# Will this change to a Trainium2 kernel pass its check?

The kernel runs 3 model parts in a row (pythia1b, helium, granmoe) on the 8 cores of one Trainium2 chip. It is written with Tile and Bass and kept as a source tree under src/, which a build step joins into one file. The check builds it, runs it in the instruction-level simulator with the race detector on, and compares the outputs with a reference. The source before the change passes.

## The change

~~~diff
--- a/src/common/exchange.py
+++ b/src/common/exchange.py
@@ -47,6 +47,7 @@
 def all_sent(k):
     for name in k.ports:
         k.hold(k.pool, sent(k, name))
+    k.pool.wait_ge(k.beacon_sent, len(k.beacons))
 def _engines(rank):
     return ALL_ENGINES if rank < CORES // 2 else 8
 def arrival(k, name):
@@ -67,4 +68,25 @@
     _send(k, name, every, mine, after, repeat="R p f -> S p R f")
 def row_transfer(piece, rows):
     return lambda rank: rows[:, rank * OWN : (rank + 1) * OWN], piece
+def beacon(k, name, *after):
+    sems = [k.tc.alloc_semaphore(f"beacon_{name}_{r}") for r in range(CORES)]
+    if not hasattr(k, "beacons"):
+        k.beacons, k.beacon_sent = [], k.tc.alloc_semaphore("beacon_sent")
+    k.beacons.append(sems)
+    for arm in k.pool.switch_core_id(n=NODE_CORES):
+        rank = arm.logical % CORES
+        root = PhysicalAddress.from_phys(logical_to_physical_core_id(arm.logical - rank))
+        mask = get_dma_mask_from_physical(arm.pa.phys, root.phys)
+        mask &= -mask
+        for mark in after:
+            k.pool.wait_ge(mark.sem, mark.value)
+        k.pool.remote_sem_update(sems[rank], k.beacon_sent, root.pnc, root.rid, mask)
+        if rank:
+            for r in range(CORES):
+                k.pool.sem_inc(sems[r], 1)
+def record(k, *which):
+    for sems in [k.beacons[w] for w in which]:
+        for r in (4, 0, 1, 5, 2, 6, 3, 7):
+            k.sp.wait_ge(sems[r], 1)
+            k.done("sp", k.sp.nop())
 
--- a/src/granmoe/body.py
+++ b/src/granmoe/body.py
@@ -1,3 +1,4 @@
+from src.common import exchange
 from src.common.fold import to_rows
 from src.common.kit import take
 from src.common.shapes import LATE
@@ -11,6 +12,7 @@
     k.act.preload_act_table_set("natural_log_exp_and_others")
     late, lane_0 = second.down_late(k, (0, 1, 2, 3)), h_finish.fold_on_dve(k, 0)
     squared = project.inputs(k, 6)
+    exchange.beacon(k, "xready", k.x_ready)
     take(lane_1)
     h_body.send_lane(k, 1)
     project.root(k, 7, squared)
@@ -19,6 +21,7 @@
     project.keep(k, 5, projected)
     scored = attend.scores(k, 4)
     powers = attend.powers(k, 4, attend.top(k, 4, scored))
+    exchange.beacon(k, "scored", scored)
     take(late)
     k.late_parts = k.now("act")
     take(lane_0)
--- a/src/schedule.py
+++ b/src/schedule.py
@@ -19,6 +19,7 @@
         layer_three(k)
         section.finish("x w_v w_q w_k h_a h_m", k.up_done)
         section.finish("w_gate h_up_lo h_up_hi", k.gate_up_done)
+        exchange.record(k, 0, 1, 2, 3)
         store.rows_landed(k, section, "rows_b", sent(k, "part_h1"))
         section.finish("rows_early", k.piece_early)
         section.finish("rows_h0 rows_h1", *k.pieces_h)
@@ -27,6 +28,8 @@
         with k.open(rows) as section:
             store.rows_landed(k, section, rows)
         out(k)
+    with k.open("dbg", ends=("sp",)):
+        exchange.record(k, 4)
     with k.open("final"):
         g_finish.fold(k, 1)
         exchange.all_sent(k)
@@ -71,16 +74,19 @@
     jobs = [row_transfer(k.a["piece_b"][:, n, :], k.a["rows_b"][:, n]) for n in range(2)]
     exchange.to_root(k, [exchange.Job("rows_b", jobs, (*k.pieces_b, gated))])
     exchange.gather(k, "x", k.a["send_x"], k.a["recv_x"], k.shared, gated)
+    exchange.beacon(k, "xsend")
     h_body.early_rows(k)
     take(h_body.down_lane(k, 0))
     h_body.send_lane(k, 0)
     exchange.to_root(k, [exchange.Job("rows_early", [row_transfer(k.a["piece_early"], k.a["rows_early"])], (k.piece_early,))])
     prepare.sort_values(k)
 def layer_three(k):
+    exchange.beacon(k, "arrx", arrival(k, "x"))
     lane_1 = h_body.down_lane(k, 1)
     take(lane_1, 2)
     g_body.decode(k, lane_1)
     second.send_late(k, k.late_parts, arrival(k, "gated"))
+    exchange.beacon(k, "late")
     g_body.late_rows(k)
     z = exchange.Job("z", [(lambda rank: k.a["recv_z"][:, rank, :], k.a["g_part"])], (k.part_z,), from_root=False)
     rows = [exchange.Job(f"rows_h{n}", [row_transfer(k.a["piece_h"][:, n, :], k.a[f"rows_h{n}"])], (k.pieces_h[n],)) for n in range(2)]
~~~

## Review

The change adds beacons, a remote semaphore update plus local increments on pool, and records that make sp wait on them. This read asks how src/common/exchange.py defines sent, arrival and the existing semaphore counts next to the new functions.

~~~text
$ cat -n src/common/exchange.py | sed -n '1,75p'
1	from typing import NamedTuple
2	from concourse.libnrt import PhysicalAddress
3	from concourse.replica_groups import get_dma_mask_from_physical, logical_to_physical_core_id
4	from src.common.order import Mark
5	from src.common.shapes import CORES, OWN
6	NODE_CORES, ALL_ENGINES = 128, 16
7	class Port:
8	    def __init__(self, k, name):
9	        self.arrived, self.sent = (k.tc.alloc_semaphore(f"{kind}_{name}") for kind in ("arrived", "sent"))
10	        self.total, self.own = 0, k.pool.remote_dma_broadcast_local_sem_inc
11	def _open(k, name, after):
12	    port = k.ports[name] = Port(k, name)
13	    k.hold(k.pool, *after)
14	    return port
15	def _send(k, name, out, in_, after, **pattern):
16	    port = _open(k, name, after)
17	    inst = k.pool.remote_dma_broadcast_einops(out, in_, port.arrived, port.sent, **pattern)
18	    port.total = inst.ins.remote_sem_inc()
19	class Job(NamedTuple):
20	    name: str
21	    transfers: list
22	    after: tuple
23	    from_root: bool = True
24	def to_root(k, jobs):
25	    ports = [Port(k, job.name) for job in jobs]
26	    for port, job in zip(ports, jobs):
27	        senders = range(0 if job.from_root else 1, CORES)
28	        port.total, port.own = sum(_engines(r) for r in senders) * len(job.transfers), ALL_ENGINES * len(job.transfers)
29	        k.ports[job.name] = port
30	    for arm in k.pool.switch_core_id(n=NODE_CORES):
31	        rank = arm.logical % CORES
32	        root = PhysicalAddress.from_phys(logical_to_physical_core_id(arm.logical - rank))
33	        mask = get_dma_mask_from_physical(arm.pa.phys, root.phys)
34	        assert mask.bit_count() == _engines(rank)
35	        for port, job in zip(ports, jobs):
36	            for mark in job.after:
37	                k.pool.wait_ge(mark.sem, mark.value)
38	            sent = 0
39	            if rank or job.from_root:
40	                for to, source in job.transfers:
41	                    k.pool.remote_dma(to(rank), source, port.arrived, port.sent, root.pnc, root.rid, mask)
42	                    sent += _engines(rank)
43	            if rank:
44	                k.pool.sem_inc(port.arrived, port.total)
45	            if sent < port.own:
46	                k.pool.sem_inc(port.sent, port.own - sent)
47	def all_sent(k):
48	    for name in k.ports:
49	        k.hold(k.pool, sent(k, name))
50	def _engines(rank):
51	    return ALL_ENGINES if rank < CORES // 2 else 8
52	def arrival(k, name):
53	    return Mark(k.ports[name].arrived, k.ports[name].total, None)
54	def sent(k, name):
55	    return Mark(k.ports[name].sent, k.ports[name].own, None)
56	def signal(k, name, *after):
57	    port = _open(k, name, after)
58	    inst = k.pool.remote_sem_update_broadcast(port.arrived, port.sent)
59	    port.total = inst.ins.remote_sem_inc()
60	def scatter(k, name, send, recv, *after):
61	    _send(k, name, recv, send, after, rearrange="R p S t -> S p R t")
62	def lane_of(ap, lane):
63	    return ap.rearrange("p (i j) t -> p j i t", j=2)[:, lane]
64	def both_lanes(ap):
65	    return ap.rearrange("p (i j) t -> p i (j t)", j=2)
66	def gather(k, name, mine, every, *after):
67	    _send(k, name, every, mine, after, repeat="R p f -> S p R f")
68	def row_transfer(piece, rows):
69	    return lambda rank: rows[:, rank * OWN : (rank + 1) * OWN], piece
~~~

The lines showed ports built from two semaphores each, with counts kept in total and own, and to_root using the same per-rank switch the beacon copies. This read asks where src/schedule.py places the records and which sections and calls precede them.

~~~text
$ cat -n src/schedule.py | sed -n '1,80p'
1	from src.common import consts, exchange, store, vectors
2	from src.common.exchange import arrival, row_transfer, sent
3	from src.common.kit import take
4	from src.granmoe import body as g_body
5	from src.granmoe import finish as g_finish
6	from src.granmoe import load as g_load
7	from src.granmoe import prepare
8	from src.granmoe import project
9	from src.helium import body as h_body
10	from src.helium import load as h_load
11	from src.pythia1b import load, prompt, second
12	def run(k):
13	    with k.open("constants", ends=("pool",)):
14	        consts.emit(k)
15	        prepare.constants(k)
16	    with k.open("stack") as section:
17	        layer_one(k)
18	        layer_two(k)
19	        layer_three(k)
20	        section.finish("x w_v w_q w_k h_a h_m", k.up_done)
21	        section.finish("w_gate h_up_lo h_up_hi", k.gate_up_done)
22	        store.rows_landed(k, section, "rows_b", sent(k, "part_h1"))
23	        section.finish("rows_early", k.piece_early)
24	        section.finish("rows_h0 rows_h1", *k.pieces_h)
25	    store.prompt_b(k)
26	    for rows, out in (("rows_early", store.prompt_early), ("rows_h0", store.helium_0), ("rows_h1", store.helium_1), ("rows_late", store.prompt_late)):
27	        with k.open(rows) as section:
28	            store.rows_landed(k, section, rows)
29	        out(k)
30	    with k.open("final"):
31	        g_finish.fold(k, 1)
32	        exchange.all_sent(k)
33	    store.decoded(k)
34	def layer_one(k):
35	    for sp_half, act_half in zip(load.prompt(k, 0), load.prompt(k, 1)):
36	        k.stream.load(k.sp, *sp_half)
37	        k.stream.load(k.act, *act_half)
38	    vectors.load_gains(k)
39	    vectors.load_small(k)
40	    out, narrow, gate = load.out(k), g_load.projections(k), h_load.gate(k)
41	    k.stream.feed(load.projections(k) + load.up(k) + out[:4])
42	    vectors.load_own(k)
43	    k.stream.feed([narrow[0], out[4], narrow[1]])
44	    prompt.front(k)
45	    prompt.projections(k)
46	    past = g_load.past(k, "k_past", "k_past")
47	    k.stream.feed([gate[0], narrow[2], gate[1], *past, *gate[2:], *h_load.up_low(k)], k.k_filled)
48	    prompt.attention_and_up(k)
49	    k.hold(k.pool, k.softmax_done)
50	    project.clear(k)
51	    second.up_first_half(k)
52	    k.stream.feed(h_load.up_high(k), k.up_done)
53	    second.down_second_half(k)
54	    second.turn_keys(k)
55	    k.folded_b = [second.gather_half_b(k, lane) for lane in range(2)][-1]
56	    prepare.repeat_keys(k)
57	    rest = h_load.down(k) + g_load.past(k, "v_past", "v_stage") + g_load.output(k)
58	    k.stream.feed(rest, arrival(k, "y1"), sent(k, "y1"), k.keys_read)
59	    second.down_early(k, range(0, 16, 2))
60	    second.send_early(k)
61	    prepare.load_library(k)
62	    h_body.squares(k, 0)
63	    h_body.squares(k, 1)
64	def layer_two(k):
65	    h_body.inputs(k)
66	    h_body.gate_and_up(k)
67	    exchange.signal(k, "gated", k.gate_up_done)
68	    prepare.clear_parts(k)
69	    h_body.down_first(k)
70	    gated = arrival(k, "gated")
71	    jobs = [row_transfer(k.a["piece_b"][:, n, :], k.a["rows_b"][:, n]) for n in range(2)]
72	    exchange.to_root(k, [exchange.Job("rows_b", jobs, (*k.pieces_b, gated))])
73	    exchange.gather(k, "x", k.a["send_x"], k.a["recv_x"], k.shared, gated)
74	    h_body.early_rows(k)
75	    take(h_body.down_lane(k, 0))
76	    h_body.send_lane(k, 0)
77	    exchange.to_root(k, [exchange.Job("rows_early", [row_transfer(k.a["piece_early"], k.a["rows_early"])], (k.piece_early,))])
78	    prepare.sort_values(k)
79	def layer_three(k):
80	    lane_1 = h_body.down_lane(k, 1)
~~~

With the diff, the lines showed that the records of beacons 0 to 3 are traced in stack before rows_landed of rows_b, and the record of beacon 4 in dbg, after the rows. They did not show the body that beacons xready and scored sit in. This read asks how src/granmoe/body.py orders decode, and which instructions stand on either side of the two beacons there.

~~~text
$ cat -n src/granmoe/body.py | sed -n '1,70p'
1	from src.common.fold import to_rows
2	from src.common.kit import take
3	from src.common.shapes import LATE
4	from src.granmoe import attend, finish, project
5	from src.helium import body as h_body
6	from src.helium import finish as h_finish
7	from src.pythia1b import finish as p_finish
8	from src.pythia1b import second
9	FILL = 2
10	def decode(k, lane_1):
11	    k.act.preload_act_table_set("natural_log_exp_and_others")
12	    late, lane_0 = second.down_late(k, (0, 1, 2, 3)), h_finish.fold_on_dve(k, 0)
13	    squared = project.inputs(k, 6)
14	    take(lane_1)
15	    h_body.send_lane(k, 1)
16	    project.root(k, 7, squared)
17	    projected = project.products(k, 5)
18	    take(late, FILL)
19	    project.keep(k, 5, projected)
20	    scored = attend.scores(k, 4)
21	    powers = attend.powers(k, 4, attend.top(k, 4, scored))
22	    take(late)
23	    k.late_parts = k.now("act")
24	    take(lane_0)
25	    folded = h_finish.fold(k, 1, 0)
26	    attend.sums(k, (6, 7), powers)
27	    halves = [(slice(96 * n, 96 * n + 96), k.a["piece_h"][:, n, :]) for n in range(2)]
28	    k.pieces_h = to_rows(k, k.a["own_h"], halves, 2, ("act", "dve"), folded, k.folded_h)
29	    mixed = attend.mix(k, 5)
30	    k.part_z = attend.output(k, 4, mixed)
31	    finish.residual(k, 6)
32	def late_rows(k):
33	    folded = p_finish.fold_late(k, 5)
34	    (k.piece_late,) = to_rows(k, k.a["own_late"], [(slice(0, LATE), k.a["piece_late"])], 7, ("act",), folded)
~~~

In call order the beacons are xsend, arrx, xready, scored, late. This read asks how Mark, hold and Section.finish turn into waits in src/common/order.py.

~~~text
$ cat -n src/common/order.py | sed -n '1,80p'
1	from typing import NamedTuple
2	ENGINES = ("pe", "act", "dve", "pool", "sp")
3	class Mark(NamedTuple):
4	    sem: object
5	    value: int
6	    section: str | None
7	class Count:
8	    def __init__(self, k, name, step=1):
9	        self.k, self.sem, self.step, self.value = k, k.tc.alloc_semaphore(name), step, 0
10	    def mark(self, inst):
11	        inst.then_inc(self.sem, self.step)
12	        self.value += self.step
13	        return self.now()
14	    def now(self):
15	        return Mark(self.sem, self.value, self.k.section.name)
16	class Bank:
17	    def __init__(self, number):
18	        self.number, self.free = number, ()
19	class Section:
20	    def __init__(self, k, name, ends):
21	        self.k, self.name, self.ends, self.finished = k, name, ends, {}
22	    def finish(self, names, *marks):
23	        for name in names.split():
24	            self.finished[name] = marks
25	    def __enter__(self):
26	        k = self.k
27	        assert k.section is None
28	        k.section, k.seen = self, {}
29	        for count in k.all_counts():
30	            count.value = 0
31	        for bank in k.banks:
32	            bank.free = ()
33	        k.a.touched.clear()
34	        k.loaded.clear()
35	        self.done = {}
36	        k.tc.no_sync_barrier()
37	        self.critical = k.tc.tile_critical(name=self.name, done=self.done)
38	        self.critical.__enter__()
39	        return self
40	    def __exit__(self, kind, value, trace):
41	        k = self.k
42	        if kind is None:
43	            self.list_done()
44	        k.section = None
45	        stop = self.critical.__exit__(kind, value, trace)
46	        if kind is None:
47	            k.tc.no_sync_barrier()
48	        return stop
49	    def list_done(self):
50	        k = self.k
51	        ends = [k.counts[name].now() for name in self.ends if k.counts[name].value]
52	        lists = {(m.sem, m.value): [] for marks in self.finished.values() for m in marks}
53	        free = {f"bank{b.number}": b.free for b in k.banks}
54	        for name in sorted(k.a.touched):
55	            marks = self.finished.get(name) or free.get(name) or ends
56	            for mark in marks:
57	                assert mark.section == self.name, f"{name}: finished at a mark of section {mark.section}"
58	                lists.setdefault((mark.sem, mark.value), []).append(k.a.whole(name))
59	        for c in k.all_counts():
60	            if c.value:
61	                lists.setdefault((c.sem, c.value), [])
62	        self.done.update(lists)
63	def hold(k, engine, marks):
64	    for mark in marks:
65	        if mark is None:
66	            continue
67	        assert mark.section in (None, k.section.name), f"a mark of section {mark.section} is waited for in {k.section.name}"
68	        key = (id(engine), id(mark.sem))
69	        if k.seen.get(key, 0) < mark.value:
70	            engine.wait_ge(mark.sem, mark.value)
71	            k.seen[key] = mark.value
~~~

The helpers k.open, k.hold, k.done and k.now are used by the diff but no printed line defines them. This read of src/common/kit.py asks what k.open does with ends, which counters k.done can advance, and whether sp has one.

~~~text
$ cat -n src/common/kit.py | sed -n '1,60p'
1	from itertools import islice
2	from concourse import mybir
3	from src.common.order import ENGINES, Bank, Count, Section, hold
4	from src.common.stream import Stream
5	ALU = mybir.AluOpType
6	ACT = mybir.ActivationFunctionType
7	class Kit:
8	    def __init__(self, tc, arena, ins, outs):
9	        self.tc, self.nc, self.a, self.ins, self.outs = tc, tc.nc, arena, ins, outs
10	        self.pe, self.act, self.dve = tc.nc.tensor, tc.nc.scalar, tc.nc.vector
11	        self.pool, self.sp = tc.nc.gpsimd, tc.nc.sync
12	        self.counts = {name: Count(self, "count_" + name) for name in ENGINES}
13	        self.banks = [Bank(b) for b in range(8)]
14	        self.section, self.seen = None, {}
15	        self.stream = Stream(self)
16	        self.small = {name: Count(self, "small_" + name, step=16) for name in ("gains", "trig", "biases", "rest")}
17	        self.loaded, self.ports, self.squared = {}, {}, ()
18	    def all_counts(self):
19	        return [*self.counts.values(), *self.stream.slots, *self.small.values()]
20	    def open(self, name, ends=("pe", "act", "dve")):
21	        return Section(self, name, ends)
22	    def hold(self, engine, *marks):
23	        hold(self, engine, marks)
24	    def done(self, engine, inst):
25	        return self.counts[engine].mark(inst)
26	    def settle(self, engine, inst):
27	        mark = self.done(engine, inst)
28	        self.hold(getattr(self, engine), mark)
29	        return mark
30	    def now(self, engine):
31	        return self.counts[engine].now()
32	    def bank(self, number):
33	        self.hold(self.pe, *self.banks[number].free)
34	        self.banks[number].free = ()
35	    def release(self, number, *marks):
36	        self.banks[number].free += marks
37	def take(steps, n=99):
38	    for _ in islice(steps, n):
39	        pass
~~~

The lines read so far did not show what k.x_ready and the result of attend.scores are. This search asks where x_ready, scores and the other users of sp or pool waits stand in src.

~~~text
$ grep -rnE 'x_ready|def scores|return k\.(now|done)|k\.sp\b|"sp"|wait_ge' src
src/schedule.py:36:        k.stream.load(k.sp, *sp_half)
src/common/stream.py:18:            self.load(self.k.sp, name, out, in_, *after)
src/common/order.py:2:ENGINES = ("pe", "act", "dve", "pool", "sp")
src/common/order.py:70:            engine.wait_ge(mark.sem, mark.value)
src/common/vectors.py:22:        k.small["trig"].mark(k.sp.dma_start(out=k.a["trig_raw"][:, n], in_=v))
src/common/vectors.py:24:        k.small["biases"].mark(k.sp.dma_start(out=out, in_=in_))
src/common/vectors.py:26:        k.small["biases"].mark(k.sp.dma_start(out=k.a["row_trig"][:, n, :], in_=k.ins["granmoe_" + name][:, :]))
src/common/vectors.py:28:    rank = k.sp.partition_id()
src/common/vectors.py:31:    k.small["rest"].mark(k.sp.dma_start(out=k.a["x_own"], in_=own))
src/common/fold.py:6:    return k.done("pe", last)
src/common/exchange.py:37:                k.pool.wait_ge(mark.sem, mark.value)
src/common/store.py:5:    k.hold(k.sp, arrival(k, rows), *more)
src/common/store.py:6:    k.sp.clobber_nop([k.sp.lower_ap(k.a[rows])])
src/common/store.py:7:    section.finish(rows, k.done("sp", k.sp.nop()))
src/common/store.py:9:    k.sp.dma_start(out=out, in_=rows, cond=k.is_root)
src/common/store.py:22:        (k.sp, k.act)[i % 2].dma_start(out=k.outs[2][:, 256 * i : 256 * i + 256], in_=k.a["g_out"][PADDED * i : PADDED * i + SEQS, :])
src/common/norms.py:8:    return k.done("dve", k.dve.bn_aggr(moments, stats))
src/common/norms.py:11:    return k.done("act", k.act.activation(out, out, ACT.Exp, scale=-0.5))
src/common/norms.py:16:    return k.done("act", k.act.activation(junk, rows, ACT.Square, bias=sums[:, 1:2], accum_out=sums[:, 2:3]))
src/pythia1b/norm.py:7:    return k.done("dve", k.dve.tensor_scalar(x, x, mean, root, op, ALU.mult))
src/pythia1b/spread.py:16:    return k.done("pe", last)
src/pythia1b/mlp.py:16:    return k.done("pe", last)
src/pythia1b/rope.py:6:    return k.done("pe", k.pe.matmul(k.a.f32(bank, 64, T), k.a["turn"], k.a[name][0:64, 0, :], start=True, stop=True))
src/pythia1b/rope.py:14:    return k.done("dve", k.dve.tensor_tensor(v, tmp[:, 0, :], tmp[:, 1, :], ALU.add))
src/pythia1b/finish.py:21:    return k.done("pe", inst)
src/pythia1b/attend.py:6:def scores(k, n, bank):
src/pythia1b/attend.py:13:    return k.done("pe", k.pe.matmul(out[:, n * P : keys], k.a["ident"], k.a["causal"], start=False, stop=True))
src/pythia1b/attend.py:29:    return k.done("dve", k.dve.tensor_scalar(p, p, total[:, 1:2], None, ALU.mult))
src/granmoe/project.py:22:    k.x_ready = k.done("dve", k.dve.tensor_copy(x, out.rearrange("p (d t) -> p d t", t=SEQS)))
src/granmoe/project.py:23:    k.release(bank, k.x_ready)
src/granmoe/project.py:24:    k.hold(k.dve, k.x_ready)
src/granmoe/project.py:25:    return k.done("dve", k.dve.tensor_tensor(k.a["g_sq"], x, x, ALU.mult))
src/granmoe/project.py:40:    k.hold(k.pe, k.x_ready)
src/granmoe/project.py:45:    return k.done("pe", last)
src/granmoe/attend.py:7:def scores(k, bank):
src/granmoe/attend.py:18:    return k.done("pe", last)
src/granmoe/attend.py:24:    return k.done("pool", k.pool.partition_all_reduce(top[:, 1, :], top[:, 0, :], P, bass_isa.ReduceOp.max))
src/granmoe/attend.py:32:    return k.done("act", k.act.activation(k.a["g_p"], diff, ACT.Exp, scale=SCORE_SCALE))
src/granmoe/attend.py:66:    return k.done("dve", k.dve.tensor_tensor(mixed, tmp[:, 2, :], tmp[:, 0, :], ALU.mult))
src/helium/down.py:14:    return k.done("pe", last)
(42 lines in all)
~~~

hold refuses a mark of another section, marks without a section excepted, and k.x_ready is a dve mark of src/granmoe/project.py line 22. Hazards so far: beacon_sent reached by unequal increments, section clears, pool blocking. The beacon uses remote_sem_update, which no printed line defines. This search asks where lib describes the engine mask and the local increment of such an update.

~~~text
$ grep -rnE 'remote_sem_update|RemoteSemUpdate|dma_engine_mask|local_sem_inc' lib/concourse
(library or docs, not printed)
~~~

The earlier search in src gave lines 7, 18, 24, 32 and 66 of src/granmoe/attend.py, with def scores at line 7. This read asks what pool runs between scores and the scored beacon, and on which marks it waits.

~~~text
$ cat -n src/granmoe/attend.py | sed -n '1,70p'
1	from concourse import bass_isa, mybir
2	from src.common.kit import ACT, ALU
3	from src.common.shapes import P
4	from src.granmoe.config import LANES, NEW, PADDED, PAIRS, ROWS, SCORE_SCALE, SEQS
5	def rows_of(lane):
6	    return ROWS if lane < LANES - 1 else NEW + 1
7	def scores(k, bank):
8	    k.bank(bank)
9	    k.hold(k.pe, k.q_ready)
10	    out = k.a.f32(bank, P, LANES, 48)
11	    for lane in range(LANES):
12	        if lane == LANES - 1:
13	            k.hold(k.pe, k.key_ready)
14	        for pair in range(PAIRS):
15	            q = k.a["g_q"][:, pair, :, :].rearrange("p a g -> p (a g)")
16	            keys = k.a["keys_t"][:, pair, ROWS * lane : ROWS * lane + P]
17	            last = k.pe.matmul(out[:, lane, 4 * pair : 4 * pair + 4], keys, q, start=True, stop=True)
18	    return k.done("pe", last)
19	def top(k, bank, scored):
20	    out, top = k.a.f32(bank, P, LANES, 48), k.a["g_top"]
21	    k.hold(k.dve, scored)
22	    over_lanes = k.dve.tensor_reduce(top[:, 0, :], out.rearrange("p l n -> p n l"), axis=mybir.AxisListType.X, op=ALU.max)
23	    k.hold(k.pool, k.done("dve", over_lanes))
24	    return k.done("pool", k.pool.partition_all_reduce(top[:, 1, :], top[:, 0, :], P, bass_isa.ReduceOp.max))
25	def powers(k, bank, found):
26	    out, diff = k.a.f32(bank, P, LANES, 48), k.a["g_diff"]
27	    k.hold(k.dve, found)
28	    every = k.a["g_top"][:, 1, :].unsqueeze(1).broadcast_to([P, LANES, 48])
29	    subtracted = k.done("dve", k.dve.tensor_tensor(diff, out, every, ALU.subtract))
30	    k.release(bank, subtracted)
31	    k.hold(k.act, subtracted)
32	    return k.done("act", k.act.activation(k.a["g_p"], diff, ACT.Exp, scale=SCORE_SCALE))
33	def sums(k, banks, powers):
34	    for bank in banks:
35	        k.bank(bank)
36	    k.hold(k.pe, powers)
37	    p, total, new = k.a["g_p"], k.a.f32(banks[0], P, 48), k.a.f32(banks[1], P, 48)
38	    for lane in range(LANES):
39	        rows = rows_of(lane)
40	        last = k.pe.matmul(total, k.a["ones"][:rows, :], p[:rows, lane, :], start=lane == 0, stop=lane == LANES - 1)
41	    summed = k.done("pe", last)
42	    weighed = k.done("pe", k.pe.matmul(new, k.a["pick_new"], p[: NEW + 1, LANES - 1, :], start=True, stop=True))
43	    tmp = k.a["g_tmp"]
44	    k.hold(k.dve, summed)
45	    k.settle("dve", k.dve.reciprocal(tmp[:, 0, :], total))
46	    k.dve.tensor_tensor(tmp[:, 0, :], tmp[:, 0, :], k.a["parity"].rearrange("p r a g -> p (r a g)"), ALU.mult)
47	    k.hold(k.dve, weighed)
48	    v = k.a["g_v"].unsqueeze(2).broadcast_to([P, SEQS, 2])
49	    both = k.dve.tensor_tensor(tmp[:, 1, :].rearrange("p (t g) -> p t g", g=2), new.rearrange("p (t g) -> p t g", g=2), v, ALU.mult)
50	    ready = k.done("dve", both)
51	    for bank in banks:
52	        k.release(bank, ready)
53	def mix(k, bank):
54	    k.bank(bank)
55	    k.hold(k.pe, k.values_made)
56	    out, p = k.a.f32(bank, P, 48), k.a["g_p"]
57	    for pair in range(PAIRS):
58	        for lane in range(LANES):
59	            v, weights = k.a["v_past"][:, lane, P * pair : P * (pair + 1)], p[:ROWS, lane, 4 * pair : 4 * pair + 4]
60	            last = k.pe.matmul(out[:, 4 * pair : 4 * pair + 4], v, weights, start=lane == 0, stop=lane == LANES - 1)
61	    tmp = k.a["g_tmp"]
62	    k.hold(k.dve, k.done("pe", last), k.now("dve"))
63	    added = k.settle("dve", k.dve.tensor_tensor(tmp[:, 2, :], tmp[:, 1, :], out, ALU.add))
64	    k.release(bank, added)
65	    mixed = k.a["g_mix"][:, :PAIRS].rearrange("p r a g -> p (r a g)")
66	    return k.done("dve", k.dve.tensor_tensor(mixed, tmp[:, 2, :], tmp[:, 0, :], ALU.mult))
67	def output(k, bank, mixed):
68	    k.bank(bank)
69	    k.hold(k.pe, mixed, *k.stream.marks("g_wo"))
70	    out = k.a.f32(bank, P, 256)
~~~

The lines so far did not show all the pool instructions. This search asks for each line in src that uses k.pool, or the strings that put work on pool.

~~~text
$ grep -rnE 'k\.pool|"pool"|gpsimd' src
src/schedule.py:13:    with k.open("constants", ends=("pool",)):
src/schedule.py:49:    k.hold(k.pool, k.softmax_done)
src/common/kit.py:11:        self.pool, self.sp = tc.nc.gpsimd, tc.nc.sync
src/common/order.py:2:ENGINES = ("pe", "act", "dve", "pool", "sp")
src/common/consts.py:17:    return k.pool.affine_select(out=ap, in_=ap, pattern=[[-step, ap.shape[-1]]], base=-shift, channel_multiplier=1, compare_op=OPS.not_equal, fill=value)
src/common/consts.py:19:    pool, a = k.pool, k.a
src/common/consts.py:20:    k.settle("pool", pool.memset(a["ident"], 0.0))
src/common/consts.py:25:    k.settle("pool", pool.memset(a["causal"], 0.0))
src/common/consts.py:28:    k.settle("pool", pool.memset(a["turn"], 0.0))
src/common/consts.py:29:    k.settle("pool", diagonal(k, a["turn"], 32, -1.0))
src/common/consts.py:30:    k.settle("pool", diagonal(k, a["turn"], -32, 1.0))
src/common/vectors.py:74:    k.hold(k.pool, k.biases_made)
src/common/vectors.py:75:    k.done("pool", k.pool.tensor_tensor(bias[:, B_OUT:], bias[:, B_O:B_DOWN], bias[:, B_DOWN : B_DOWN + 2], ALU.add))
src/common/exchange.py:10:        self.total, self.own = 0, k.pool.remote_dma_broadcast_local_sem_inc
src/common/exchange.py:13:    k.hold(k.pool, *after)
src/common/exchange.py:17:    inst = k.pool.remote_dma_broadcast_einops(out, in_, port.arrived, port.sent, **pattern)
src/common/exchange.py:30:    for arm in k.pool.switch_core_id(n=NODE_CORES):
src/common/exchange.py:37:                k.pool.wait_ge(mark.sem, mark.value)
src/common/exchange.py:41:                    k.pool.remote_dma(to(rank), source, port.arrived, port.sent, root.pnc, root.rid, mask)
src/common/exchange.py:44:                k.pool.sem_inc(port.arrived, port.total)
src/common/exchange.py:46:                k.pool.sem_inc(port.sent, port.own - sent)
src/common/exchange.py:49:        k.hold(k.pool, sent(k, name))
src/common/exchange.py:58:    inst = k.pool.remote_sem_update_broadcast(port.arrived, port.sent)
src/granmoe/project.py:9:    k.pool.memset(k.a["g_x"], 0.0)
src/granmoe/project.py:10:    k.cleared = k.settle("pool", k.pool.memset(k.a["g_mix"], 0.0))
src/granmoe/prepare.py:10:    k.settle("pool", k.pool.memset(parity, 0.0))
src/granmoe/prepare.py:11:    k.settle("pool", k.pool.memset(parity[0:64, :, 0, :], 1.0))
src/granmoe/prepare.py:12:    k.settle("pool", k.pool.memset(parity[64:128, :, 1, :], 1.0))
src/granmoe/prepare.py:13:    k.settle("pool", k.pool.memset(pick, 0.0))
src/granmoe/prepare.py:14:    k.settle("pool", diagonal(k, pick, NEW, 1.0, step=0))
src/granmoe/prepare.py:34:    k.hold(k.pool, *k.keys_made)
src/granmoe/prepare.py:35:    k.keys_repeated = k.done("pool", k.pool.tensor_copy(k.a["keys_t"][:, :, PAST:], k.a["keys_t"][:, :, : COLUMNS - PAST]))
src/granmoe/prepare.py:37:    k.settle("pool", k.pool.partition_all_reduce(k.a["row_sum"][:, 0, :], k.a["row_max"][:, 0, :], P, bass_isa.ReduceOp.max))
src/granmoe/prepare.py:39:    k.hold(k.pool, k.gate_up_done)
src/granmoe/prepare.py:40:    k.settle("pool", k.pool.memset(k.a["recv_z"], 0.0))
src/granmoe/attend.py:23:    k.hold(k.pool, k.done("dve", over_lanes))
src/granmoe/attend.py:24:    return k.done("pool", k.pool.partition_all_reduce(top[:, 1, :], top[:, 0, :], P, bass_isa.ReduceOp.max))
~~~

The k.pool list showed no sp wait by pool; powers and top wait only on earlier marks. The local increment of a one-engine update is still open. This search asks how lib examples count the local semaphore of remote_sem_update.

~~~text
$ grep -rnE 'local_sem|peer_dma_mask & -|wait_ge|remote_sem_update' lib/concourse/kernels/custom_comms/bii_rdh_invariant.py
(library or docs, not printed)
~~~

bii_rdh_invariant.py lines 541 to 550 showed an update to the HBM sibling with a one-bit mask that adds one to each of its two semaphores; if the same holds towards the root, five beacons bring beacon_sent to five. Blocking of pool is open. This read asks where k.x_ready is set and which marks lie under it.

~~~text
$ cat -n src/granmoe/project.py | sed -n '1,46p'
1	from src.common.exchange import arrival
2	from src.common.kit import ALU
3	from src.common.norms import inverse_root
4	from src.common.shapes import CORES, P
5	from src.granmoe.config import PAIRS, PAST, SEQS, TILES, WIDTH
6	def by_group(ap):
7	    return ap.rearrange("p g (r a) -> p r a g", a=2)
8	def clear(k):
9	    k.pool.memset(k.a["g_x"], 0.0)
10	    k.cleared = k.settle("pool", k.pool.memset(k.a["g_mix"], 0.0))
11	def inputs(k, bank):
12	    k.bank(bank)
13	    out = k.a.f32(bank, P, TILES * SEQS)
14	    for j in range(2):
15	        lane = out.rearrange("p (i j t) -> p j i t", i=4, j=2)[:, j]
16	        k.pe.matmul(lane, k.a["ident"], k.a[f"recv_y{j}"][:, 0:4, 168:192], start=j == 0, stop=False, skip_group_check=True)
17	    k.hold(k.pe, arrival(k, "x"))
18	    for r in range(CORES):
19	        last = k.pe.matmul(out, k.a["ident"], k.a["recv_x"][:, r, :], start=False, stop=r == CORES - 1, skip_group_check=True)
20	    x = k.a["g_x"][:, :, :SEQS]
21	    k.hold(k.dve, k.done("pe", last), k.cleared)
22	    k.x_ready = k.done("dve", k.dve.tensor_copy(x, out.rearrange("p (d t) -> p d t", t=SEQS)))
23	    k.release(bank, k.x_ready)
24	    k.hold(k.dve, k.x_ready)
25	    return k.done("dve", k.dve.tensor_tensor(k.a["g_sq"], x, x, ALU.mult))
26	def root(k, bank, squared):
27	    k.bank(bank)
28	    k.hold(k.pe, squared)
29	    out = k.a.f32(bank, P, SEQS)
30	    for d in range(TILES):
31	        last = k.pe.matmul(out, k.a["ones"], k.a["g_sq"][:, d, :], start=d == 0, stop=d == TILES - 1)
32	    k.hold(k.act, k.done("pe", last))
33	    rooted = inverse_root(k, k.a["g_root"], out, WIDTH, k.a["eps"])
34	    k.release(bank, rooted)
35	    k.hold(k.dve, rooted)
36	    root = k.a["g_root"].rearrange("p (r a) -> p r a", a=2).unsqueeze(3).broadcast_to([P, PAIRS, 2, 2])
37	    k.settle("dve", k.dve.tensor_tensor(k.a["g_mask"], k.a["parity"], root, ALU.mult))
38	def products(k, bank):
39	    k.bank(bank)
40	    k.hold(k.pe, k.x_ready)
41	    out = k.a.f32(bank, P, 4, SEQS)
42	    for slot, w in enumerate((k.a["f_q"][:, :, 0, :], k.a["f_q"][:, :, 1, :], k.a["f_k"], k.a["f_v"])):
43	        for d in range(TILES):
44	            last = k.pe.matmul(out[:, slot, :], w[:, d, :], k.a["g_x"][:, d, :SEQS], start=d == 0, stop=d == TILES - 1)
45	    return k.done("pe", last)
46	def keep(k, bank, projected):
~~~

Does the changed kernel pass?

## Verdict

1. The change adds five beacons: each rank increments one semaphore on the root, and sp waits for them in stack and in dbg. No tile or bank is altered; the sp mark listed at the end of stack rises by 32.
2. Counts: on the root, sems[r] gains one from rank r; elsewhere the pool adds one to each. sp waits for 1. Each update has a one-bit mask; bii_rdh_invariant.py lines 541 to 550 show one increment on either side for such an update to the HBM sibling. If the same holds towards the root, beacon_sent ends at 5, the value all_sent awaits.
3. Early increments: src/schedule.py lines 72 and 73 put the wait for gated on pool ahead of xsend. Call order is xsend, arrx, xready, scored, late, so record(4) names late.
4. Blocking: pool newly waits for arrival x, x_ready and scored. project.py lines 17 to 22 and attend.py lines 8 to 18 set the last two from marks traced earlier; the x gather precedes arrx. sp loads are traced before the records, and the pool lines read wait for no sp count.
5. Sections: order.py resets and lists the sp count, which rises by 32 in stack before rows_b and by 8 in dbg.
6. Still open: descriptor-ring room for five one-engine updates, and any limit on dispatches. Both likely hold. The main risk, a blocked pool, should not fire.

Forecast: passes.

## The check

~~~text
tile_stack_pythia1b_helium_granmoe.py: 42 modules, 1623 lines
Relative error of output 0 in the simulator: 4.123e-03
Relative error of output 1 in the simulator: 4.884e-03
Relative error of output 2 in the simulator: 4.895e-03
1 passed
~~~

## What the pass rests on

The check printed 1 passed with three small relative errors, so the changed kernel passes this check. The three local increment lines in beacon supply the counts that sp awaits on ranks 1 to 7, whose remote updates all go to the root. Does the kernel hang when those lines are taken away?

In beacon, each remote update goes to the root's semaphore of the sending rank. A core with a rank other than 0 gets its counts from the pool's local sem_inc over the eight semaphores, while record makes sp wait for 1 on each, on every core. Without these increments the eight semaphores stay at 0 there. The sp queues of workers 2 to 8 should stop at the first wait of record, which is for beacon_xsend_4, and a deadlock of the run should name that semaphore. The root keeps its eight remote increments and should not stop at these waits.

~~~diff
--- a/src/common/exchange.py
+++ b/src/common/exchange.py
@@ -81,9 +81,6 @@
         for mark in after:
             k.pool.wait_ge(mark.sem, mark.value)
         k.pool.remote_sem_update(sems[rank], k.beacon_sent, root.pnc, root.rid, mask)
-        if rank:
-            for r in range(CORES):
-                k.pool.sem_inc(sems[r], 1)
 def record(k, *which):
     for sems in [k.beacons[w] for w in which]:
         for r in (4, 0, 1, 5, 2, 6, 3, 7):
~~~

A deadlock of the run is likely, after the build succeeds: core 3 should wait on sp for a semaphore named beacon_xsend_4 to reach 1.

~~~text
tile_stack_pythia1b_helium_granmoe.py: 42 modules, 1620 lines
E   concourse.bass_interp.DeadlockException: Deadlock detected!
Core 3 deadlocked waiting for Sem138 (beacon_xsend_4), sem=0 is_ge 1 in I-7812
Core 3 deadlocked waiting for Sem101 (count_pe), sem=132 is_ge 133 in I-8411
Core 3 deadlocked waiting for Sem103 (count_dve), sem=148 is_ge 149 in I-8416
Core 3 deadlocked waiting for Sem96 (barrier_Pool_Activation_PE_DVE_SP_gather), sem=0 is_ge 4 in I-8340
Core 3 deadlocked waiting for Sem105 (count_sp), sem=0 is_ge 33 in I-8409
(cores stuck: [0, 1, 2, 3, 4, 5, 6, 7]; every core's waits and its program are in check.log)
1 failed
~~~

## Why

The new beacon in src/common/exchange.py sends each core's remote update to the root's semaphore for the sending rank, while record makes sp wait for 1 on all eight semaphores on every core. On ranks other than 0, the pool's local sem_inc supplies these counts. The changed kernel passed; with the three lines of that increment removed, the run deadlocked, and core 3 waited for beacon_xsend_4 at value 0. All eight cores were stuck, but the printed waits are core 3's and do not show where core 0 stopped. The runs do not isolate the one-bit mask, beacon_sent or the new pool waits.

In both versions that passed, to_root raises port.arrived locally on ranks other than 0; the changed one's beacon likewise raised its semaphores there, and with those increments removed core 3's wait stayed unmet.

Read before the verdict: src/common/exchange.py:1-75, src/schedule.py:1-80, src/granmoe/body.py:1-70, src/common/order.py:1-80, src/common/kit.py:1-60, src/granmoe/attend.py:1-70, src/granmoe/project.py:1-46.
